# Will this change to a Trainium2 kernel pass its check?

The kernel runs 3 model parts in a row (persimmon, moonl, qwen317) on the 8 cores of one Trainium2 chip. It is written with Tile and Bass and kept as a source tree under src/, which a build step joins into one file. The check builds it, runs it in the instruction-level simulator with the race detector on, and compares the outputs with a reference. The source before the change passes.

## The change

~~~diff
--- a/src/persimmon/attention.py
+++ b/src/persimmon/attention.py
@@ -100,7 +100,7 @@
                     normed[ahead + 1] = ln1.rows(ctx, plan, ahead + 1)
                 if len(turned_p) > 1:
                     mix_next()
-                if i >= c.TILES - 2:
+                if i >= c.TILES - 3:
                     warm.pe(ctx, 1, plan.w_o[0][:, 0, :], 0)
         while waiting or turned_p:
             if waiting:
~~~

## Review

The diff changes one bound in src/persimmon/attention.py, so that warm.pe also runs at i equal to c.TILES - 3. What does the loop around this hunk do?

~~~text
$ cat -n src/persimmon/attention.py | sed -n '50,125p'
50	        normed[0] = ln1.rows(ctx, plan, 0)
51	        for half, on in enumerate(("act", "dve")):
52	            ln1.transpose(ctx, plan, 0, normed[0], half, early, on)
53	        warm.pe(ctx, 20, plan.xs[0][:, :512])
54	        ln1.share_moments(ctx, plan)
55	        ctx.const.rest(ctx, ctx.trigger)
56	        small_pieces = heads.load_tables(ctx, plan, slice(1, c.TILES), plan.moments_arrived)
57	        heads.tables(ctx, plan, slice(0, 1))
58	        order.behind(ctx, ctx.const.widen_first(), plan.own_moments, "DVE takes the moments ahead of the vectors")
59	        ctx.stream.hold(plan.moments_arrived)
60	        loads.x(ctx, plan, (2, 3, 4, 5))
61	        ctx.stream.hold(small_pieces)
62	        loads.o(ctx, plan)
63	        loads.own_rows(ctx, plan, small_pieces)
64	        ctx.const.load_later(ctx)
65	        bias_ring = Banks(ctx, "bias", [6, 7])
66	        for i in range(AHEAD):
67	            project = qkv.Project(ctx, plan, i, ps_qk, ps_v)
68	            for n in range(4):
69	                if i == 0 and n % 2 == 0:
70	                    qkv.bias_rows(ctx, plan, bias_ring, n // 2)
71	                    qkv.scale_weights(ctx, plan, n // 2)
72	                project.quarter(n)
73	                if i:
74	                    after_quarter(project, n)
75	            normed[i + 1] = ln1.rows(ctx, plan, i + 1)
76	            if i == 0:
77	                for n in range(4):
78	                    after_quarter(project, n)
79	                heads.tables(ctx, plan, slice(1, c.TILES))
80	            for half, on in enumerate(("act", "dve")):
81	                ln1.transpose(ctx, plan, i + 1, normed[i + 1], half, early, on)
82	        normed[AHEAD + 1] = ln1.rows(ctx, plan, AHEAD + 1)
83	        for i in range(c.TILES):
84	            qkv.transpose(ctx, plan, i, turned[i], ps_t)
85	            project = qkv.Project(ctx, plan, i + AHEAD, ps_qk, ps_v) if i + AHEAD < c.TILES else None
86	            for h in range(c.MY_HEADS):
87	                n, ahead = 128 * (i + 1), i + AHEAD + 1
88	                s = scores(ctx, plan, i, h, one_bank if n <= 512 else two_banks)
89	                p, one = ctx.tile("p", [P, c.TOKENS], BF), ctx.tile("one", [P, 4], F32)
90	                softmax.rows(ctx, p[:, :n], s[:, :n], one, nc.vector)
91	                waiting.append((i, h, p))
92	                if len(waiting) > BEHIND:
93	                    turn_next()
94	                if project:
95	                    project.quarter(h)
96	                    after_quarter(project, h)
97	                if h < 2 and ahead < c.TILES:
98	                    ln1.transpose(ctx, plan, ahead, normed[ahead], h, ps_ln, "act")
99	                if h == 2 and ahead + 1 < c.TILES:
100	                    normed[ahead + 1] = ln1.rows(ctx, plan, ahead + 1)
101	                if len(turned_p) > 1:
102	                    mix_next()
103	                if i >= c.TILES - 2:
104	                    warm.pe(ctx, 1, plan.w_o[0][:, 0, :], 0)
105	        while waiting or turned_p:
106	            if waiting:
107	                turn_next()
108	            if len(turned_p) > 1:
109	                mix_next()
110	        for begin in begin_next:
111	            begin()
112	        warm.pe(ctx, 4, plan.w_o[0][:, 0, :])
~~~

The loop calls warm.pe once per head when i >= c.TILES - 2, after the mixing step, with plan.w_o[0][:, 0, :] and a fourth argument 0; the lines did not show where plan.w_o is set. Where is warm.pe defined, and what lines in src/ name warm or w_o?

~~~text
$ grep -rnE 'warm|w_o\b|def o\(' src
src/qwen317/config.py:14:    "qwen317_k_past": (None, EIGHT, None, None), "qwen317_v_past": (None, EIGHT, None, None), "qwen317_w_o": (EIGHT, None),
src/qwen317/loads.py:9:    plan.w_o = ctx.tile("q_w_o", [P, c.HEADS_A_KEY, c.WIDTH], BF)
src/qwen317/loads.py:12:    ctx.stream.rows(plan.w_o, ctx.ins["qwen317_w_o"], order="(k p) c -> p k c")
src/qwen317/out.py:20:            nc.tensor.matmul(ps[32 * a : 32 * a + 32, :], plan.mix[:, at : at + 32], plan.w_o[:, d, lo : lo + HALF],
src/moonl/plan.py:3:        self.w_o = []
src/moonl/loads.py:15:def o(ctx, plan, a):
src/moonl/loads.py:16:    tile = ctx.tile("m_w_o", [P, c.KT, 512], BF)
src/moonl/loads.py:17:    ctx.stream.rows(tile, ctx.ins["moonl_w_o"][:, 512 * a : 512 * a + 512], order="(k p) c -> p k c")
src/moonl/loads.py:18:    plan.w_o.append(tile)
src/moonl/oproj.py:17:                last = nc.tensor.matmul(y[:], plan.mixT[:, k, :], plan.w_o[a][:, k, :], start=False, stop=k == c.KT - 1)
src/moonl/oproj.py:19:            s.finish([y, plan.w_o[a]], "full")
src/schedule.py:2:from src.common import exchange, warm
src/schedule.py:113:        warm.pe(ctx, 6, plan.w_o[:, 0, :512])
src/common/warm.py:5:    ps = Banks(ctx, "warm", [bank]).next([P, 512], F32)
src/common/places.py:19:    "w_o": (16, *(W + 24 + 16 * a for a in range(4))),
src/common/places.py:35:    "m_w_o": (12, W, W + 12, A + 39),
src/common/places.py:47:    "q_kT": (8, W + 16, A + 24), "q_w_qkv": (16, W + 60), "q_w_o": (8, W + 76),
src/persimmon/attention.py:2:from src.common import evac, order, softmax, turn, warm
src/persimmon/attention.py:53:        warm.pe(ctx, 20, plan.xs[0][:, :512])
src/persimmon/attention.py:104:                    warm.pe(ctx, 1, plan.w_o[0][:, 0, :], 0)
src/persimmon/attention.py:112:        warm.pe(ctx, 4, plan.w_o[0][:, 0, :])
src/persimmon/loads.py:40:def o(ctx, plan):
src/persimmon/loads.py:41:    plan.w_o = columns(ctx, "persimmon_w_o", "w_o", [P, c.KT, 512], 4, "(k p) c -> p k c")
src/persimmon/oproj.py:23:                last = ctx.nc.tensor.matmul(y[:], mix, plan.w_o[a][:, k, :], start=False, stop=k == c.KT - 1)
src/persimmon/oproj.py:25:            s.finish([y, plan.w_o[a]], "full")
~~~

The loop at lines 83 to 104 uses ps_qk, ps_v, ps_t, ps_ln, one_bank, two_banks, turn_next and mix_next, none defined in the lines shown. On which PSUM banks do these lie, and what do turn_next and mix_next do?

~~~text
$ cat -n src/persimmon/attention.py | sed -n '1,50p'
1	from concourse import mybir
2	from src.common import evac, order, softmax, turn, warm
3	from src.common.arena import Banks
4	from src.common.types import BF, CORES, F32, P
5	from src.persimmon import config as c
6	from src.persimmon import heads, ln1, loads, qkv
7	BEHIND, AHEAD = 2, 2
8	def scores(ctx, plan, i, h, ring):
9	    nc, n = ctx.nc, 128 * (i + 1)
10	    s = ring.next([P, max(n, 512)], F32)
11	    for a in range(0, n, 512):
12	        b = min(a + 512, n)
13	        nc.tensor.matmul(s[:, a:b], plan.qT[:, h, 128 * i : 128 * i + 128], plan.kT[:, h // 2, a:b], start=True, stop=b < n)
14	    nc.tensor.matmul(s[:, n - 128 : n], ctx.const.ident[:], ctx.const.mask[:], start=False, stop=True)
15	    return s
16	def turn_p(ctx, i, p, ps_t):
17	    ps, pT = ps_t.next([P, c.TILES, P], BF), ctx.tile("pT", [P, c.TILES, P], BF)
18	    turn.blocks(ctx, ps, p, 0, i + 1)
19	    evac.copy(ctx, pT[:, : i + 1, :], ps[:, : i + 1, :], on="act")
20	    return pT
21	def mix(ctx, plan, i, heads, out):
22	    for k in range(i + 1):
23	        for h, pT in heads:
24	            lo = 64 * (h % 2)
25	            ctx.nc.tensor.matmul(out[lo : lo + 64, :], plan.v[:, k, 64 * h : 64 * h + 64], pT[:, k, :], start=k == 0, stop=k == i)
26	def run(ctx, plan, begin_next):
27	    nc = ctx.nc
28	    plan.qT, plan.kT = ctx.tile("qT", [P, c.MY_HEADS, c.TOKENS], BF), ctx.tile("kT", [P, c.PAIRS, c.TOKENS], BF)
29	    nc.vector.memset(plan.qT[:], 0.0)
30	    plan.v = ctx.tile("v", [P, c.TILES, c.MY_COLS], BF)
31	    plan.send = ctx.tile("mix_out", [P, CORES, c.PAIRS, c.TILES, 16], BF)
32	    plan.h = ctx.tile("h", [P, c.KT, c.TOKENS], BF)
33	    ps_qk, ps_v, ps_t, ps_m = (Banks(ctx, name, [bank]) for name, bank in (("qk", 0), ("v", 1), ("turn", 6), ("mix", 7)))
34	    one_bank, two_banks, ps_ln = Banks(ctx, "s", [2, 3, 4]), Banks(ctx, "s2", [2, 4]), Banks(ctx, "ln1", [5])
35	    early, waiting, turned_p, turned, normed = Banks(ctx, "ln1", [2, 3, 4, 5]), [], [], {}, {}
36	    def turn_next():
37	        i, h, p = waiting.pop(0)
38	        turned_p.append((i, h, turn_p(ctx, i, p, ps_t)))
39	    def mix_next():
40	        (i, h, first), (_, _, second) = turned_p.pop(0), turned_p.pop(0)
41	        out = ps_m.next([P, P], F32)
42	        mix(ctx, plan, i, ((h, first), (h + 1, second)), out)
43	        evac.copy(ctx, plan.send[:, :, h // 2, i, :], out[:].rearrange("p (s j) -> p s j", j=16), on="dve")
44	    def after_quarter(project, n):
45	        if n == 1:
46	            turned[project.i] = heads.norm_and_turn(ctx, plan, project.i, project.qk)
47	        if n == 3:
48	            evac.copy(ctx, plan.v[:, project.i, :], project.v[:, 0, :], on="act")
49	    with ctx.tc.manual_schedule(engines={mybir.EngineType.PE}):
50	        normed[0] = ln1.rows(ctx, plan, 0)
~~~

Printed lines put qk in bank 0, v in bank 1, and warm.py line 5 takes the bank it is given; line 104 passes 0, likely as the bank. Hazard A: at i = TILES-3 a Project still exists (i + AHEAD = TILES-1), so warm may meet its live qk tile in bank 0. Hazard B: PE, under manual order, may block there. How does src/common/warm.py use the bank?

~~~text
$ cat -n src/common/warm.py | sed -n '1,20p'
1	from src.common.arena import Banks
2	from src.common.types import F32, P
3	BANK = 7
4	def pe(ctx, count, values, bank=BANK):
5	    ps = Banks(ctx, "warm", [bank]).next([P, 512], F32)
6	    for _ in range(count):
7	        ctx.nc.tensor.matmul(ps[:], ctx.const.ident[:], values, start=True, stop=True)
~~~

Warm.py line 5 builds Banks(ctx, "warm", [bank]) and calls next; Banks is imported from src.common.arena in attention.py line 3. Where in src/common does that class place a tile in a bank, and which lines there deal with release or a previous owner?

~~~text
$ grep -rnE 'class |def |release|bank|free' src/common/arena.py
6:class Arena:
7:    def __init__(self, tc):
10:        self.ps = self.stack.enter_context(tc.psum_pool(name="banks", bufs=1))
11:    def _tag(self, name):
14:    def tile(self, name, shape, dtype):
22:    def bank(self, name, shape, dtype, bank):
23:        return self.ps.tile(shape, dtype, name=name, tag=self._tag(name), offset=bank * BANK)
24:    def close(self):
26:class Banks:
27:    def __init__(self, ctx, name, banks):
28:        self.mem, self.name, self.banks, self.turn = ctx.mem, name, list(banks), 0
29:    def next(self, shape, dtype):
30:        bank = self.banks[self.turn % len(self.banks)]
32:        return self.mem.bank(self.name, shape, dtype, bank)
~~~

Attention.py line 85 builds qkv.Project with ps_qk and ps_v, and line 95 calls its quarter(h). When does Project take its tile from bank 0, and which quarters write it with PE?

~~~text
$ cat -n src/persimmon/qkv.py | sed -n '1,60p'
1	from src.common import evac, order, turn
2	from src.common.types import BF, F32, P
3	from src.persimmon import config as c
4	PARTS = ((0, 2), (2, 3))
5	def scale_weights(ctx, plan, part):
6	    lo, hi = PARTS[part]
7	    if part == 0:
8	        plan.w_qkv = ctx.tile("w_qkv", [P, 3, c.KT, c.MY_COLS], BF)
9	    for k in range(c.KT):
10	        mul = ctx.nc.vector.tensor_scalar_mul(plan.w_qkv[:, lo:hi, k, :], plan.w_in[part][:, :, k, :], ctx.const.col("persimmon_g_a", k))
11	        order.behind(ctx, mul, plan.own_moments, "DVE takes the own moments first")
12	def bias_rows(ctx, plan, ring, part):
13	    nc, (lo, hi) = ctx.nc, PARTS[part]
14	    if part == 0:
15	        plan.b_col = ctx.tile("b_col", [P, c.KT, 32], BF)
16	        nc.vector.memset(plan.b_col[:], 0.0)
17	        order.behind(ctx, nc.vector.tensor_copy(plan.b_col[:, :, 0:1], ctx.const.raw_cols("persimmon_b_a", c.KT).unsqueeze(2)),
18	                     plan.last_norm, "DVE takes the first tile first")
19	        plan.bias = ctx.tile("bias", [P, 3, c.MY_COLS], BF)
20	    ps = ring.next([P, hi - lo, c.MY_COLS], F32)
21	    for k in range(c.KT):
22	        g = k % 4
23	        nc.tensor.matmul(ps[32 * g : 32 * g + 32], plan.b_col[:, k, :], plan.w_in[part][:, :, k, :], start=k < 4,
24	                         stop=g > 0 and k >= c.KT - 4)
25	    nc.tensor.matmul(ps[0:32], ctx.const.ident[0:1, 0:32], plan.b_qkv[:, lo:hi], start=False, stop=True)
26	    evac.copy(ctx, plan.bias[:, lo:hi, :], ps[:])
27	class Project:
28	    def __init__(self, ctx, plan, i, ps_qk, ps_v):
29	        self.ctx, self.plan, self.i = ctx, plan, i
30	        self.qk, self.v = ps_qk.next([P, 2, c.MY_COLS], F32), ps_v.next([P, 1, c.MY_COLS], F32)
31	    def quarter(self, n):
32	        nc, plan, i = self.ctx.nc, self.plan, self.i
33	        out, lo, hi = ((self.qk, 0, 2), (self.v, 2, 3))[n // 2]
34	        for k in range(8 * (n % 2), 8 * (n % 2) + 8):
35	            nc.tensor.matmul(out[:], plan.h[:, k, 128 * i : 128 * i + 128], plan.w_qkv[:, lo:hi, k, :], start=k == 0, stop=False)
36	        if n % 2:
37	            nc.tensor.matmul(out[:], self.ctx.const.ones[:], plan.bias[:, lo:hi, :], start=False, stop=True)
38	def transpose(ctx, plan, i, rows, ps_t):
39	    ps, cols = ps_t.next([P, 4, P], BF), slice(128 * i, 128 * i + 128)
40	    turn.blocks(ctx, ps, rows, 0, 4)
41	    evac.copy(ctx, plan.kT[:, :, cols], ps[:, 2:4, :], on="act")
42	    for par, on in enumerate(("act", "dve")):
43	        half = slice(64 * par, 64 * par + 64)
44	        evac.copy(ctx, plan.qT[half, par::2, cols], ps[half, 0:2, :], on=on)
~~~

In qkv.py, Project takes qk at construction, line 30, and quarters 0 and 1 write it, lines 33 to 37; heads.norm_and_turn reads it after n == 1. So warm at h == 0 lands between quarter 0 and quarter 1. What does the whole arena file show about the pool, tags and offset?

~~~text
$ cat -n src/common/arena.py | sed -n '1,40p'
1	from contextlib import ExitStack
2	from src.common.places import PLACES, SBUF_KB
3	KB = 1024
4	BANK = 2 * KB
5	SIZE = {"bfloat16": 2, "float32": 4}
6	class Arena:
7	    def __init__(self, tc):
8	        self.stack, self.count, self.turns = ExitStack(), 0, {}
9	        self.sb = self.stack.enter_context(tc.sbuf_pool(name="arena", bufs=1))
10	        self.ps = self.stack.enter_context(tc.psum_pool(name="banks", bufs=1))
11	    def _tag(self, name):
12	        self.count += 1
13	        return f"{name}_{self.count}"
14	    def tile(self, name, shape, dtype):
15	        size, *slots = PLACES[name]
16	        turn = self.turns[name] = self.turns.get(name, -1) + 1
17	        offset, need = int(slots[turn % len(slots)] * KB), SIZE[dtype.name]
18	        for n in shape[1:]:
19	            need *= n
20	        assert need <= size * KB and offset + need <= SBUF_KB * KB and offset % 32 == 0, (name, need, size, offset)
21	        return self.sb.tile(shape, dtype, name=name, tag=self._tag(name), offset=offset)
22	    def bank(self, name, shape, dtype, bank):
23	        return self.ps.tile(shape, dtype, name=name, tag=self._tag(name), offset=bank * BANK)
24	    def close(self):
25	        self.stack.close()
26	class Banks:
27	    def __init__(self, ctx, name, banks):
28	        self.mem, self.name, self.banks, self.turn = ctx.mem, name, list(banks), 0
29	    def next(self, shape, dtype):
30	        bank = self.banks[self.turn % len(self.banks)]
31	        self.turn += 1
32	        return self.mem.bank(self.name, shape, dtype, bank)
~~~

Arena line 23 places each bank tile at an explicit offset in one psum_pool under a tag; that grep did not show what happens when a tile with another tag lies there. Where do the docs speak of tiles at a given offset, overlap and release?

~~~text
$ grep -rnE 'offset=|overlap|last (use|access|read)|releas' docs
(library or docs, not printed)
~~~

The release rule for a tile at a fixed offset must be known to tell a deadlock from a data race. Where in src/ are norm_and_turn, MY_HEADS, TILES and MY_COLS set, so that the tile size, the loop length and the reader of qk are known?

~~~text
$ grep -rnE 'def norm_and_turn|^ *(MY_HEADS|TILES|MY_COLS|PAIRS|TOKENS|MY_HEADS, .*) *=|MY_HEADS.*=|TILES.*=' src/persimmon
src/persimmon/config.py:6:TILES = TOKENS // 128
src/persimmon/config.py:8:MY_HEADS = HEADS // CORES
src/persimmon/config.py:9:PAIRS = MY_HEADS // 2
src/persimmon/config.py:10:MY_COLS = MY_HEADS * HEAD
src/persimmon/heads.py:34:def norm_and_turn(ctx, plan, i, qk):
~~~

The search pointed to docs/trainium-docs/programming-models/02-tile.md lines 48 to 56: tiles at an offset may overlap, and Tile makes the first write of a later one wait for earlier tiles there. What exactly must that wait meet, and what happens when the earlier tile is used again after it?

~~~text
$ cat -n docs/trainium-docs/programming-models/02-tile.md | sed -n '25,90p'
(library or docs, not printed)
~~~

The config grep gave MY_HEADS as HEADS // CORES and TILES as TOKENS // 128, without their values; these decide whether i = TILES-3 runs h from 0 with a quarter on each side of warm. What are HEADS, TOKENS and HEAD?

~~~text
$ cat -n src/persimmon/config.py | sed -n '1,20p'
1	from src.common.types import CORES, OWN
2	TOKENS, WIDTH, HEADS, HEAD, HIDDEN = 768, 2048, 32, 64, 8192
3	ROT = 16
4	EPS = 1e-5
5	SCALE = 0.125
6	TILES = TOKENS // 128
7	KT = WIDTH // 128
8	MY_HEADS = HEADS // CORES
9	PAIRS = MY_HEADS // 2
10	MY_COLS = MY_HEADS * HEAD
11	MY_TOKENS = TILES * OWN
12	MY_HIDDEN = HIDDEN // CORES
13	HT = MY_HIDDEN // 128
14	EIGHT = ("core_a", "core_b", "hbm")
15	SHARDS = {
16	    "persimmon_w_q": (None, EIGHT), "persimmon_w_k": (None, EIGHT), "persimmon_w_v": (None, EIGHT),
17	    "persimmon_b_q": (EIGHT,), "persimmon_b_k": (EIGHT,), "persimmon_b_v": (EIGHT,),
18	    "persimmon_w_up": (None, EIGHT), "persimmon_b_up": (EIGHT,), "persimmon_w_down": (EIGHT, None),
19	}
20	def moments_tile(core):
~~~

The config grep also pointed to heads.py line 34 for norm_and_turn, which attention.py line 46 calls with project.qk after quarter 1. Which engines read qk there, and does any of those reads stand after the warm matmul at h == 0?

~~~text
$ cat -n src/persimmon/heads.py | sed -n '25,75p'
25	        for half in range(2):
26	            lo, hi = 16 * half, 16 * half + 16
27	            ops.append(nc.vector.scalar_tensor_tensor(full[:, :, lo:hi], cs[:, :, 0, :], factor, g(lo, hi), ALU.mult, ALU.mult))
28	            other = 16 - lo
29	            ops.append(nc.vector.scalar_tensor_tensor(swing[:, :, lo:hi], cs[:, :, 1, :], factor * (2 * half - 1), g(other, other + 16),
30	                                                      ALU.mult, ALU.mult))
31	        ops.append(nc.vector.tensor_scalar_mul(full[:, :, 32:], g(32, 64), factor))
32	    for op in ops:
33	        order.behind(ctx, op, plan.last_norm, "DVE takes the norm ahead of the tables")
34	def norm_and_turn(ctx, plan, i, qk):
35	    nc = ctx.nc
36	    sq, qn, one = ctx.tile("sq", [P, 512], F32), ctx.tile("qn", [P, 512], F32), ctx.tile("stats", [P, 40], F32)
37	    tmp, out = ctx.tile("tmp", [P, 2, 256], F32), ctx.tile("turned", [P, 512], BF)
38	    by_head = lambda t: t.rearrange("p (h d) -> p h d", d=c.HEAD)
39	    flat = qk.rearrange("p a c -> p (a c)")
40	    nc.scalar.activation(sq[:], flat, ACT.Square)
41	    nc.vector.reduce_sum(one[:, 0:8], by_head(sq[:]), axis=AX.X)
42	    norms.inverse_root(ctx, one[:, 8:16], one[:, 0:8], c.EPS, 1.0 / c.HEAD)
43	    nc.vector.tensor_tensor(by_head(qn[:]), by_head(flat), one[:, 8:16].unsqueeze(2).broadcast_to([P, 8, c.HEAD]), ALU.mult)
44	    split = lambda t: t.rearrange("p (a h d) -> p a h d", a=2, d=c.HEAD)
45	    q4, o4 = split(qn[:]), split(out[:])
46	    wide = lambda t, a, b: t[:, i, :, a:b].unsqueeze(2).broadcast_to([P, 2, 4, b - a])
47	    u, t = (tmp[:, k, :].rearrange("p (a h d) -> p a h d", a=2, d=32) for k in range(2))
48	    nc.gpsimd.tensor_tensor(u, q4[:, :, :, 0:32], wide(plan.table, 0, 32), ALU.mult)
49	    nc.gpsimd.tensor_tensor(o4[:, :, :, 32:64], q4[:, :, :, 32:64], wide(plan.table, 32, 64), ALU.mult)
50	    nc.vector.tensor_tensor(t[:, :, :, 0:16], q4[:, :, :, 16:32], wide(plan.swing, 0, 16), ALU.mult)
51	    nc.vector.tensor_tensor(t[:, :, :, 16:32], q4[:, :, :, 0:16], wide(plan.swing, 16, 32), ALU.mult)
52	    nc.gpsimd.tensor_tensor(o4[:, :, :, 0:32], u, t, ALU.add)
53	    return out
~~~

The docs section read says that a tile's first write at an offset waits for the last use of earlier tiles on its bytes. Config.py gives TILES 768 // 128 = 6, so the added tile is i = 3. heads.py lines 40 and 43 read qk on the scalar and vector engines, after quarter 1, which PE must write after warm. Does the check report a deadlock?

## Verdict

1. With TILES = 6, the bound falls from i >= 4 to i >= 3, so warm.pe(..., 0) also runs after each head of i = 3.
2. Before: attention.py line 85 builds a Project only while i + 2 < 6. At i = 4 and 5 there is none, so no qk tile in bank 0 was in mid-use.
3. Now: at i = 3 Project 5 takes qk in bank 0 (attention.py line 33, qkv.py line 30). At h = 0, quarter 0 writes it with start at k = 0 (line 35). Warm.py line 5 then allocates a [P, 512] F32 tile in bank 0, through arena.py line 23, under a different tag at the same offset.
4. Tile makes the first warm matmul wait for the last use of qk. Those uses are quarter 1 at h = 1 (PE, qkv.py lines 35 and 37) and the reads at heads.py lines 40 and 43.
5. PE is under manual_schedule (attention.py line 49), likely kept in program order, which puts quarter 1 behind warm. Warm waits for quarter 1, and quarter 1 stands behind warm: a cycle.
6. Silent overwrite of the partial sum, giving wrong values or a race: closed by the wait in step 4, which covers overlapping offsets.
7. The earlier read of plan.w_o[0]: its load is issued at line 62, before the loop. Its place was printed (src/common/places.py line 19), but the lines of its wait and the whole list of tiles on those bytes were not read, so this stays open, with little weight beside step 5.
8. Result: deadlock, most likely found by the build.

Forecast: deadlock.

## The check

~~~text
tile_stack_persimmon_moonl_qwen317.py: 45 modules, 1609 lines
E   concourse.bass_interp.DeadlockException: Deadlock detected!
E   Tile w_down_1446 (needed by I-4991, InstRemoteWaitInc from src/common/stream.py:14) is waiting for a slot of tag 'w_down_266' of pool 'arena' (bufs=1); live tiles on the bytes of that tag's free slots: w_qkv_366.
E   Tile w_down_1451 (needed by I-4996, InstRemoteWaitInc from src/common/stream.py:14) is waiting for a slot of tag 'w_down_267' of pool 'arena' (bufs=1); live tiles on the bytes of that tag's free slots: w_qkv_366.
E   Tile w_down_1456 (needed by I-5001, InstRemoteWaitInc from src/common/stream.py:14) is waiting for a slot of tag 'w_down_268' of pool 'arena' (bufs=1); live tiles on the bytes of that tag's free slots: w_qkv_366.
E   Tile w_down_1461 (needed by I-5006, InstRemoteWaitInc from src/common/stream.py:14) is waiting for a slot of tag 'w_down_269' of pool 'arena' (bufs=1); live tiles on the bytes of that tag's free slots: bias_346.
E   Tile warm_1047 (needed by I-1048, InstMatmult from src/common/warm.py:7) is waiting for a slot of tag 'warm_174' of pool 'banks' (bufs=1); live tiles on the bytes of that tag's free slots: qk_1022.
E   If tiles on the same bytes must be live at the same time, give one of them other bytes, for example with offset= or a larger ring window.
Core 0 deadlocked waiting for tile slot w_down_1446 (space=SB, bytes=1048576, tag=Some("w_down_266_arena_95")) in I-4991
Core 0 deadlocked waiting for tile slot w_down_1451 (space=SB, bytes=1048576, tag=Some("w_down_267_arena_95")) in I-4996
Core 0 deadlocked waiting for tile slot w_down_1456 (space=SB, bytes=1048576, tag=Some("w_down_268_arena_95")) in I-5001
Core 0 deadlocked waiting for tile slot w_down_1461 (space=SB, bytes=1048576, tag=Some("w_down_269_arena_95")) in I-5006
Core 0 deadlocked waiting for tile slot warm_1047 (space=PSUM, bytes=262144, tag=Some("warm_174_banks_98")) in I-1048
(cores stuck: [0]; every core's waits and its program are in check.log)
1 failed
~~~

## Finding the cause

The check reports a deadlock and names warm_1047 waiting for bytes held by qk_1022. A cure must keep warming at i = 3, and w_o[0] must be loadable by then. The earlier grep put w_o at W + 24 + 16a in src/common/places.py line 19. Which tiles share the bytes of w_o[0], and does one live past i = 3?

~~~text
$ cat -n src/common/places.py | sed -n '1,60p'
1	SBUF_KB = 207.5
2	W, A = 16.5, 145.0
3	def _const(byte, size):
4	    return (size / 1024, byte / 1024)
5	CONST = {
6	    "ident": _const(0, 256), "mask": _const(256, 256), "ones": _const(512, 256), "pick": _const(768, 32),
7	    "vec": _const(800, 480), "eps": (32 / 1024, 1280 / 1024, 1312 / 1024), "own16": _const(1344, 32), "own": _const(1376, 192),
8	    "source": _const(9248, 96), "vec_rows": _const(1632, 256), "vec_raw": _const(1888, 256), "pick_i": _const(2848, 1152),
9	    "stats": (160 / 1024, *((2144 + 160 * i) / 1024 for i in range(4))),
10	    "rows": _const(4000, 4096),
11	    "x_own": _const(8096, 4096),
12	    "q_raw": _const(8096, 1024), "own_row": _const(9120, 64), "head": _const(9184, 32), "head_block": _const(9216, 32),
13	    "table": _const(12192, 3072), "swing": _const(15264, 1536),
14	    "m_turn_k": _const(12192, 512), "m_turn_q": _const(12704, 512), "m_cs": _const(13216, 256),
15	    "q_table": _const(13472, 2048), "of_batch": _const(15520, 1024),
16	}
17	PERSIMMON = {
18	    "w_qk_in": (16, W + 24), "w_v_in": (8, W + 40), "w_qkv": (24, W),
19	    "w_o": (16, *(W + 24 + 16 * a for a in range(4))),
20	    "w_up": (16, *(W + 88.5 + 16 * m for m in range(2))),
21	    "w_down": (8, W, W + 8, W + 16, W + 120.5),
22	    "h": (24, A), "b_qkv": (1.5, A + 59.5), "bias": (1.5, W + 124.5), "moments": (1 / 32, A + 56.5), "first_moments": (1 / 32, A + 56.625, A + 56.6875), "all_moments": (1 / 4, A + 56.75), "x_mine": (4, A + 47), "b_col": (1, A + 57),
23	    "x": (4, *(W + 88.5 + 4 * i for i in range(6))), "n1": (4, *(W + 112.5 + 4 * i for i in range(3))),
24	    "qT": (6, A + 24), "kT": (3, A + 30), "v": (3, A + 33), "sq": (2, A + 36), "qn": (2, A + 38, A + 40), "turned": (1, A + 42, A + 43),
25	    "tmp": (2, A + 44), "p": (1.5, A + 47, A + 48.5, A + 50), "pT": (1.5, A + 51.5, A + 53, A + 54.5),
26	    "one": (1 / 32, *(A + 56 + i / 32 for i in range(16))), "mix_out": (3, A + 56.5), "mix_in": (3, A + 59.5),
27	    "cs": (0.5, A + 46), "gains": (0.5, A + 46.5),
28	    "x1": (8, A + 24), "n2": (4, A + 32), "h2": (3, A + 36), "h2_all": (9, A, A + 3, A + 9, A + 15),
29	    "hid": (12, A + 39), "relu": (1.5, A + 51, A + 52.5, A + 54), "y0": (4, A + 51),
30	    "part": (6, A + 56, A + 32), "arrived": (6, *(A + 6 * a for a in range(4))),
31	}
32	MOONL = {
33	    "m_w_q": (54, W + 24), "m_w_kv": (10.5, W + 78),
34	    "m_w_lift": (18, W + 88.5), "m_w_kT": (9, W + 106.5),
35	    "m_w_o": (12, W, W + 12, A + 39),
36	    "m_w_gu": (24, W + 24), "m_w_down": (12, W + 48),
37	    "m_n1": (3, W + 115.5), "m_h": (2, W + 118.5), "m_lat_own": (1, W + 120.5), "m_lat": (5, A), "m_latT": (5, A + 5),
38	    "m_qT": (2, A + 10), "m_rot": (1.5, A + 12), "m_t1": (3, A + 13.5), "m_t2": (3, W + 121.5), "m_rotT": (1, W + 124.5),
39	    "m_qL": (5.75, A + 32), "m_p": (1.25, A + 56, A + 57.25, A + 58.5), "m_pT": (2, A + 18, A + 20), "m_mixL": (5.75, A + 24),
40	    "m_mixT": (2, A + 30), "m_one": (1 / 32, *(A + 55 + i / 32 for i in range(16))), "m_sq": (1, A + 38),
41	    "m_x3": (6, A + 32), "m_n3": (3, A + 39), "m_h3": (2, A + 42), "m_h3_all": (7.5, W + 88.5, W + 91, W + 96),
42	    "m_hid": (5, A + 44), "m_th": (1.25, A + 10, A + 11.25), "m_gate": (1.25, A + 12.5, A + 13.75),
43	    "m_part": (3, A + 55, A + 58, W + 103.5, W + 88.5), "m_arrived": (3, A, A + 3, A + 6, A + 16, A + 19), "m_y1": (3, W + 116),
44	}
45	QWEN = {
46	    "k_past": (4, A + 10, W + 106.5, W + 84, W + 110.5), "v_past": (16, W),
47	    "q_kT": (8, W + 16, A + 24), "q_w_qkv": (16, W + 60), "q_w_o": (8, W + 76),
48	    "q_sums": (1 / 32, A + 61), "q_sq": (1, A + 22.5), "q_n": (4, W + 119), "q_hT_own": (0.5, W + 123), "q_hT": (4, W + 24),
49	    "q_h": (4, W + 31), "q_part": (1, W + 35), "q_arrived": (8, W + 36), "q_y2": (1, W + 44), "q_one": (0.125, W + 45),
50	    "q_qk": (1, W + 45.125), "q_u": (1, W + 46.125), "q_t": (1, W + 28), "q_sq2": (1, W + 29), "q_qkv": (0.75, W + 30),
51	    "q_qm": (1, A + 10), "q_p": (1, A + 11), "q_pT": (1, A + 12), "q_dot": (0.5, A + 13), "q_fresh": (0.0625, A + 13.5),
52	    "q_mix": (0.1875, A + 13.625),
53	}
54	PLACES = CONST | PERSIMMON | MOONL | QWEN
~~~

The loads of w_o start from loads.py line 40 through a function named columns, and attention.py line 62 calls it. Which call does that load go through?

~~~text
$ cat -n src/persimmon/loads.py | sed -n '1,60p'
1	import concourse.bass as bass
2	from src.common import order
3	from src.common.stream import small
4	from src.common.types import BF, OWN, P
5	from src.persimmon import config as c
6	def x(ctx, plan, tiles):
7	    for i in tiles:
8	        plan.xs[i] = ctx.tile("x", [P, c.WIDTH], BF)
9	        ctx.stream.load(plan.xs[i], (plan.xs[i][:], ctx.ins["persimmon_x"][128 * i : 128 * i + 128, :]))
10	def mine(ctx, plan):
11	    pid = ctx.nc.scalar.partition_id()
12	    plan.x_mine = ctx.tile("x_mine", [P, c.WIDTH], BF)
13	    small(ctx, plan.x_mine[:], ctx.ins["persimmon_x"][bass.ds(c.moments_tile(pid) * P, P), :])
14	def own_rows(ctx, plan, behind):
15	    pid = ctx.nc.gpsimd.partition_id()
16	    plan.x = ctx.tile("x_own", [c.MY_TOKENS, c.WIDTH], BF)
17	    for i in range(c.TILES):
18	        dma = small(ctx, plan.x[OWN * i : OWN * i + OWN, :], ctx.ins["persimmon_x"][bass.ds(pid * OWN + 128 * i, OWN), :], "gpsimd")
19	        order.after(ctx, dma, behind, "what comes earlier goes first")
20	def qkv(ctx, plan):
21	    plan.w_in = []
22	    for names in ("qk", "v"):
23	        w = ctx.tile(f"w_{names}_in", [P, len(names), c.KT, c.MY_COLS], BF)
24	        ctx.stream.load(w, *((w[:, n], ctx.ins[f"persimmon_w_{name}"].rearrange("(p k) c -> p k c", p=P)) for n, name in enumerate(names)))
25	        plan.w_in.append(w)
26	def biases(ctx, plan):
27	    plan.rows = ctx.tile("rows", [96, c.WIDTH], BF)
28	    plan.b_qkv = ctx.tile("b_qkv", [1, 3, c.MY_COLS], BF)
29	    for n, name in enumerate("qkv"):
30	        small(ctx, plan.b_qkv[:, n, :], ctx.ins[f"persimmon_b_{name}"].unsqueeze(0), "gpsimd")
31	    small(ctx, plan.rows[32:33, :], ctx.ins["persimmon_b_o"].unsqueeze(0), "gpsimd")
32	    small(ctx, plan.rows[64:65, :], ctx.ins["persimmon_b_down"].unsqueeze(0), "gpsimd")
33	def columns(ctx, weight, name, shape, count, order):
34	    tiles = []
35	    for a in range(count):
36	        tile, width = ctx.tile(name, shape, BF), shape[-1]
37	        ctx.stream.rows(tile, ctx.ins[weight][:, width * a : width * a + width], order=order)
38	        tiles.append(tile)
39	    return tiles
40	def o(ctx, plan):
41	    plan.w_o = columns(ctx, "persimmon_w_o", "w_o", [P, c.KT, 512], 4, "(k p) c -> p k c")
42	def up(ctx, plan):
43	    plan.w_up = columns(ctx, "persimmon_w_up", "w_up", [P, c.KT, 512], 2, "(p k) c -> p k c")
44	def down(ctx, plan):
45	    plan.w_down = columns(ctx, "persimmon_w_down", "w_down", [P, c.HT, 512], 4, "(k p) c -> p k c")
~~~

PSUM bank 5 is named at attention.py lines 34 and 35 for ln1, and line 97 stops its transposes once ahead reaches c.TILES. To know whether bank 5 is unused by others at i = 3: which lines in src/ build a Banks ring, and with which banks?

~~~text
$ grep -rnE 'Banks\(|\.bank\(|psum_pool' src
src/qwen317/attention.py:7:    ps = Banks(ctx, "q_qT", [5]).next([P, c.ROWS], BF)
src/qwen317/attention.py:11:    s = Banks(ctx, "q_s", [4]).next([c.ROWS, c.PAST], F32)
src/qwen317/attention.py:33:    ps, pT = Banks(ctx, "q_pT", [7]).next([P, c.ST, c.ROWS], BF), ctx.tile("q_pT", [P, c.ST, c.ROWS], BF)
src/qwen317/attention.py:37:    out = Banks(ctx, "q_mix", [5]).next([P, 2, c.BATCH], F32)
src/qwen317/take.py:21:    spread, ps = plan.n[OWN, :].rearrange("t (p k) -> t k p", k=c.KT), Banks(ctx, "q_hT", [7]).next([P, c.KT, c.BATCH], BF)
src/qwen317/heads.py:6:    ps = Banks(ctx, "q_qkv", [4]).next([c.ROWS, 4, c.HEAD], F32)
src/qwen317/out.py:10:    plan.part_ps = Banks(ctx, "q_o", [3]).next([P, HALF], F32)
src/qwen317/out.py:28:    y = Banks(ctx, "q_y2", [0]).next([P, HALF], F32)
src/moonl/latent.py:22:    turn.with_gain(ctx, Banks(ctx, "m_turn", [6, 7]), plan.n1, lambda k: plan.h[:, k, :], "moonl_g_a")
src/moonl/latent.py:25:    ps = Banks(ctx, "m_kv", [0]).next([n, c.LAT + c.ROT], F32)
src/moonl/latent.py:39:    plan.latT, ring = ctx.tile("m_latT", [P, c.LT + 1, c.TOKENS], BF), Banks(ctx, "m_latT", [6, 7])
src/moonl/down.py:11:    plan.pipe, plan.ring, plan.sums = Pipeline(ctx, "m_down"), Banks(ctx, "m_down", (0, 1, 2)), Banks(ctx, "m_sum", [6])
src/moonl/down.py:12:    plan.last_sums = Banks(ctx, "m_sums", [6, 1, 2])
src/moonl/query.py:7:    plan.qT, ring = ctx.tile("m_qT", [P, c.HEADS, n], BF), Banks(ctx, "m_q", [4, 5])
src/moonl/query.py:16:    rot, ring = ctx.tile("m_rot", [n, c.HEADS, c.ROT], BF), Banks(ctx, "m_rot", [1, 2])
src/moonl/query.py:26:    ps = Banks(ctx, "m_rotT", [3]).next([P, c.PAIRS, n], BF)
src/moonl/query.py:32:    plan.qL, ring = ctx.tile("m_qL", [P, c.LT, c.TILES, 2, c.PAIRS, 16], BF), Banks(ctx, "m_qL", [0, 1, 2, 4, 5])
src/moonl/up.py:9:    ring = Banks(ctx, "m_gu", range(2, 2 + RING))
src/moonl/attention.py:33:    one_bank, two_banks = Banks(ctx, "m_s", [0, 1, 2, 3]), Banks(ctx, "m_s2", [0, 2])
src/moonl/attention.py:34:    ps_t, ps_m, waiting, pTs = Banks(ctx, "m_pT", [4, 5]), Banks(ctx, "m_mix", [6, 7]), [], {}
src/moonl/attention.py:65:    plan.mixT, ring = ctx.tile("m_mixT", [P, c.HEADS, n], BF), Banks(ctx, "m_lift", [0, 2])
src/moonl/loads.py:41:    plan.w_kT, ring = ctx.tile("m_w_kT", [P, c.HEADS, c.LAT], BF), Banks(ctx, "m_kT", [7, 6])
src/moonl/oproj.py:10:    ring = Banks(ctx, "m_x3", [4, 5, 6])
src/moonl/oproj.py:36:    turn.with_gain(ctx, Banks(ctx, "m_turn3", [0, 1]), rows, lambda k: own[:, k * n : k * n + n], "moonl_g_m", step=2)
src/schedule.py:75:    ring = Banks(ctx, "kT", [2, 3])
src/schedule.py:85:    return lambda: [q_loads.turn_keys(ctx, after, quarter, keys[quarter], Banks(ctx, "kT", [5, 7])) for quarter in (2, 3)]
src/common/warm.py:5:    ps = Banks(ctx, "warm", [bank]).next([P, 512], F32)
src/common/arena.py:10:        self.ps = self.stack.enter_context(tc.psum_pool(name="banks", bufs=1))
src/common/arena.py:32:        return self.mem.bank(self.name, shape, dtype, bank)
src/common/consts.py:61:        turned = ctx.mem.bank("vecT", [P, count], BF, 7)
src/persimmon/down.py:30:    pipe, ring, banks = Pipeline(ctx, "down"), Banks(ctx, "down", range(6)), Banks(ctx, "sum", [6])
src/persimmon/ln2.py:27:    own, ring = ctx.tile("h2", [P, c.KT * n], BF), Banks(ctx, "turn2", [6, 7])
src/persimmon/up.py:10:    ring = Banks(ctx, "up", range(RING))
src/persimmon/attention.py:33:    ps_qk, ps_v, ps_t, ps_m = (Banks(ctx, name, [bank]) for name, bank in (("qk", 0), ("v", 1), ("turn", 6), ("mix", 7)))
src/persimmon/attention.py:34:    one_bank, two_banks, ps_ln = Banks(ctx, "s", [2, 3, 4]), Banks(ctx, "s2", [2, 4]), Banks(ctx, "ln1", [5])
src/persimmon/attention.py:35:    early, waiting, turned_p, turned, normed = Banks(ctx, "ln1", [2, 3, 4, 5]), [], [], {}, {}
src/persimmon/attention.py:65:        bias_ring = Banks(ctx, "bias", [6, 7])
src/persimmon/oproj.py:7:    ring, plan.x1_ps = Banks(ctx, "x1_ps", [0, 1, 2, 3]), []
~~~

places.py lines 18 and 19 put w_o[0] on the bytes of w_qk_in alone in the persimmon table, used before the loop at attention.py lines 70 and 71. The bank list and line 97 show bank 5 idle at i = 3: its last ln1 transpose is at i = 2, and two_banks needs n above 512. Does the kernel pass if warm uses bank 5 while a Project exists, and bank 0 afterwards?

The message names warm_1047, needed by the matmul at warm.py line 7, waiting for bytes held by qk_1022. The new bound at attention.py line 103 runs warm at i = 3, where line 85 still builds Project 5 and qkv.py line 30 gives it qk in bank 0. After quarter 0 has written qk at h = 0, warm needs bank 0 and waits for the last use of qk. That use needs quarter 1 at h = 1, which PE issues behind warm under the manual order of line 49, and then the reads at heads.py lines 40 and 43. The w_down entries wait for w_qkv and bias, whose last PE reads come in quarters of the same Project behind warm, so they are followers of the same block.

~~~diff
--- a/src/persimmon/attention.py
+++ b/src/persimmon/attention.py
@@ -101,7 +101,7 @@
                 if len(turned_p) > 1:
                     mix_next()
                 if i >= c.TILES - 3:
-                    warm.pe(ctx, 1, plan.w_o[0][:, 0, :], 0)
+                    warm.pe(ctx, 1, plan.w_o[0][:, 0, :], 5 if project else 0)
         while waiting or turned_p:
             if waiting:
                 turn_next()
~~~

The build likely finds no cycle and the check should pass. At i = 3 warm writes bank 5 behind the finished ln1 tiles, and the first score tile of banks 4 and 5 at i = 4 comes later on PE. Results do not depend on warm. The wait for the load of w_o[0] is the part least read.

~~~text
tile_stack_persimmon_moonl_qwen317.py: 45 modules, 1609 lines
Relative error of output 0 in the simulator: 3.826e-03
Relative error of output 1 in the simulator: 5.262e-03
Relative error of output 2 in the simulator: 5.652e-03
1 passed
~~~

## Why

The new bound at src/persimmon/attention.py line 103 also runs warm.pe at i = 3, where line 85 still builds Project 5, whose qk tile lies in bank 0. At h = 0 warm follows quarter 0 and takes a tile at the same offset. By 02-tile.md, the first write of a tile placed with offset= is held back until tiles written earlier on its bytes are used for the last time. Quarter 1 and the reads in heads.py lines 40 and 43 stand after warm. The build stopped with warm_1047 waiting on qk_1022; with bank 5 beside a Project, the check passed. The runs do not isolate the part of manual_schedule (line 49). Here, warming in bank 0 between two quarters writing qk deadlocked; warming there without a Project, or in bank 5 beside one, held.

Read before the verdict: src/persimmon/attention.py:50-125, src/persimmon/attention.py:1-50, src/common/warm.py:1-20, src/persimmon/qkv.py:1-60, src/common/arena.py:1-40, docs/trainium-docs/programming-models/02-tile.md:25-90, src/persimmon/config.py:1-20, src/persimmon/heads.py:25-75.
